# Will this change to a Trainium2 kernel pass its check?

The kernel runs 3 model parts in a row (f5, fnetb, gmlpl) on the 8 cores of one Trainium2 chip. It is written with Tile and Bass and kept as a source tree under src/, which a build step joins into one file. The check builds it, runs it in the instruction-level simulator with the race detector on, and compares the outputs with a reference. The source before the change passes.

## The change

~~~diff
--- a/src/f5/attention.py
+++ b/src/f5/attention.py
@@ -9,8 +9,8 @@
 def cols(q):
     return slice(q, 256, 2)
 class Attention:
-    def __init__(self, env, q, k, v, values):
-        self.env, self.nc, self.q, self.k, self.v, self.values = env, env.nc, q, k, v, values
+    def __init__(self, env, q, k, v):
+        self.env, self.nc, self.q, self.k, self.v = env, env.nc, q, k, v
         self.neg, self.rec = env.sb("neg_m", [128, 12]), env.sb("rec", [128, 2, 2, 1], F32)
         self.p = [env.sb(f"p{h}", [128, 6, C.T]) for h in range(2)]
         self.out = {g: env.sb(f"mix{g}", [128, 2, 128]) for g in range(3)}
@@ -50,7 +50,7 @@
             self.free[f"e{b}"] = self.weighed[unit] = s.mark("act", exp)
     def product(self, s, unit):
         (h, g), ps = UNITS[unit], self.o_ps[:, 0:260].rearrange("p (q h e) -> p q h e", q=2, h=2)
-        s.need("pe", self.weighed[unit], self.valued, self.free.get("o"))
+        s.need("pe", self.weighed[unit], self.free.get("o"))
         for j in range(2):
             for i in range(6):
                 mm = self.nc.tensor.matmul(ps[:, j, h, :], self.p[h][:, i, 256 * g:256 * g + 256][:, cols(j)], self.v[:, i, h, :], start=i == 0, stop=i == 5)
@@ -78,21 +78,14 @@
         env = self.env
         self.e_ps = [env.ps(f"e_ps{i}", 4 + i, (128, 2, 256)) for i in range(2)]
         self.m_ps, self.o_ps = env.ps("m_ps", 6, (1, 2, 128)), env.ps("o_ps", 7)
-        tiles = [*(t for head in self.q for t in head), *self.k, self.v, self.neg, self.rec, *self.p, *self.e_ps, self.m_ps, self.o_ps,
-                 "ident", "zeros", *self.values.tiles()]
+        tiles = [*(t for head in self.q for t in head), *self.k, self.v, self.neg, self.rec, *self.p, *self.e_ps, self.m_ps, self.o_ps, "ident", "zeros"]
         with Section(self.env, "attention", tiles) as s:
-            self.values.second(s, self.e_ps[1][:].rearrange("p a b -> p (a b)"))
             self.append(s, 0)
-            self.free["e1"] = self.values.take_second(s)
             for j in range(2):
                 self.maximum(s, 1, j)
             for unit in range(7):
                 if unit < 6:
                     self.weights(s, unit, (0, 2))
-                if unit == 0:
-                    turned, take = self.values.turn(s, self.o_ps[:])
-                    s.need("act", turned)
-                    self.free["o"] = self.valued = s.mark("act", take())
                 if unit < 4:
                     self.maximum(s, unit + 2, 0)
                 if unit == LAST_LATE + 1:
--- a/src/f5/block.py
+++ b/src/f5/block.py
@@ -1,12 +1,7 @@
 from src.common import ffn, norms, packed
-from src.common.cores import own_rows
 from src.common.env import ALU, BF
 from src.common.warm import warm
 from src.f5 import config as C
-def load_rows(env, group):
-    x = env.sb(f"x_{group.name}", [128, group.W])
-    env.stream.load(x, own_rows(x, env.ins["f5_x"], group.first, group.n_sets, env.pid, group.G))
-    return x
 def turn_mix(env, group, g, got, mixT, bank):
     nc, ps = env.nc, env.ps(f"got_ps{g}_{group.name}", bank, (128, 2, 128), BF)
     for q in range(2):
--- a/src/f5/config.py
+++ b/src/f5/config.py
@@ -21,21 +21,20 @@
 WUP = Blocks("wup", 8, HID, 1, "f5_mod", "f5_early")
 WDOWN = Blocks("wdown", 16, D, 4, "f5_front", "f5_early")
 WEIGHTS = [WO, WUP, WDOWN]
-BUFFERS = {"mod_rows": ([32, 512], F32), "mod_rest": ([32, 2, 512], F32), **{f"got{g}": ([128, 2, 128], BF) for g in range(3)},
+BUFFERS = {"mod_rows": ([32, 512], F32), **{f"xT{g}": ([128, 8, 256], BF) for g in (1, 2, 0)}, "mod_rest": ([32, 2, 512], F32), **{f"got{g}": ([128, 2, 128], BF) for g in range(3)},
            **{f"y{g}_all": ([128, 2, 768], BF) for g in (2, 1)}}
 REST_BUFFERS = {"y_early_all": ([128, 2, 1024], BF), "y_late_end": ([128, 4, 256], BF)}
 PLAN = [
     ("condr", 256, "start", "f5_front"), ("cond_t", 512, "start", "f5_front"), ("cond_s", 512, "start", "f5_front"),
     ("cond_c", 32, "start", "f5_qkv"), ("bmod", 2048, "start", "f5_qkv"), ("mod_mine", 2048, "start", "f5_front"),
-    ("mod_mine_b", 4096, "f5_mod", "f5_qkv"), ("vT0", 768, "f5_qkv", "f5_att"), ("vT1", 768, "f5_qkv", "f5_att"), ("mod_rows", 2048, "start", "f5_qkv"), ("mod_rest", 4096, "start", "f5_ffn"),
+    ("mod_mine_b", 4096, "f5_mod", "f5_qkv"), *((f"vT{_g}", 512, "f5_qkv", "f5_att") for _g in range(3)), ("mod_rows", 2048, "start", "f5_qkv"), ("mod_rest", 4096, "start", "f5_ffn"),
     ("mod_c", 32, "f5_mod", "f5_qkv"), ("mod1", 32, "f5_mod", "f5_qkv"), ("mod0", 32, "f5_mod", "f5_qkv"),
-    ("x_st0", 96, "start", "f5_qkv"), ("x_st1", 96, "start", "f5_qkv"), ("x_mv0", 32, "start", "f5_qkv"), ("x_mv1", 32, "start", "f5_qkv"),
-    ("xhat0", 2048, "x0", "f5_qkv"), ("xhat1", 2048, "x0", "f5_qkv"), ("xT0", 6144, "x0", "f5_att"), ("xT1", 6144, "x0", "f5_att"),
+    ("x_st", 96, "start", "f5_mod"), ("x_mv", 32, "start", "f5_mod"), ("x_own", 2048, "start", "f5_mod"), ("xhat", 2048, "start", "f5_mod"),
+    ("xT_own", 1536, "start", "f5_qkv"), *((f"xT{_g}", 4096, "start", "f5_qkv") for _g in range(3)),
     ("bqkv", 768, "start", "f5_qkv"), ("c_q", 32, "f5_mod", "f5_qkv"), ("c_k", 32, "f5_mod", "f5_qkv"), ("c_v", 32, "f5_mod", "f5_att"),
     ("cs", 768, "start", "f5_qkv"), ("csT", 1536, "f5_mod", "f5_qkv"), ("rope", 768, "f5_mod", "f5_qkv"),
     ("rope_f", 1536, "start", "f5_qkv"), ("cosT", 1536, "f5_mod", "f5_qkv"), ("sinT", 1536, "f5_mod", "f5_qkv"),
-    ("rope_c0", 768, "f5_qkv", "f5_qkv"), ("rope_c1", 768, "f5_qkv", "f5_qkv"),
-    ("rope_s0", 768, "f5_qkv", "f5_qkv"), ("rope_s1", 768, "f5_qkv", "f5_qkv"),
+    *((f"rope_{_n}{_i}", 512, "f5_qkv", "f5_qkv") for _n in "cs" for _i in range(2)),
     *((f"q_a{_h}{_g}", 512, "x1", "f5_att") for _h in range(2) for _g in range(3)),
     ("k_a0", 1536, "x1", "f5_att"), ("k_a1", 1536, "x1", "f5_att"),
     ("v_a", 1568, "x1", "f5_att"), ("neg_m", 32, "f5_att", "f5_att"),
@@ -44,14 +43,13 @@
 ]
 for _g, _b in ((LATE, "f5_ffn"), (EARLY, "f5_early")):
     _n, _w = _g.name, _g.W
-    PLAN += [(f"gate_a_{_n}", 4 * _w, "f5_att", _b), (f"gate_f_{_n}", 4 * _w, "f5_att", _b), (f"scale_{_n}", 4 * _w, "f5_att", _b), (f"shift_{_n}", 4 * _w, "f5_att", _b), (f"x_{_n}", 2 * _w, "f5_qkv" if _g is LATE else "f5_sent", _b),
+    PLAN += [(f"gate_a_{_n}", 4 * _w, "f5_att", _b), (f"gate_f_{_n}", 4 * _w, "f5_att", _b), (f"scale_{_n}", 4 * _w, "f5_att", _b), (f"shift_{_n}", 4 * _w, "f5_att", _b), (f"x_{_n}", 2 * _w, "f5_mod", _b),
              (f"mixT_{_n}", 16 * _g.rows, "f5_out", "f5_out" if _g is LATE else "f5_ffn"), (f"tmp_{_n}", 4 * _w, "f5_out", _b),
              (f"x1_{_n}", 4 * _w, "f5_out", _b), (f"h_{_n}", 2 * _w, "f5_out", _b),
              (f"y_{_n}", 2 * _w if _g is LATE else 2 * D, "f5_ffn", "gm_in")]
     PLAN += norms.plan(f"ln_{_n}", _g.G, "f5_out", _b) + ffn.plan(_n, _w, 2 * _w, "f5_out", _b)
 for _g in range(3):
     PLAN += [(f"mix{_g}", 512, "f5_att", "f5_out"), (f"got{_g}", 512, "start", "f5_out" if _g else "f5_ffn")]
-PLAN += [(f"x{_i}", 2048, "x0" if _i else "start", "f5_qkv") for _i in range(6)]
 PLAN += [(f"wmod{_m}", 2048, "start" if _m < 2 else "x0", "f5_mod" if _m < 2 else "f5_qkv") for _m in range(6)]
 PLAN += [(f"w{_n}", 2048, "x0", "f5_qkv") for _n in "kqv"] + [(f"w{_n}_m{_i}", 1024, "f5_qkv", "f5_att") for _n in "kqv" for _i in range(2)]
 for _w in WEIGHTS:
--- a/src/f5/front.py
+++ b/src/f5/front.py
@@ -1,31 +1,34 @@
+from concourse import bass
 from src.common import norms
+from src.common.cores import SET
 from src.common.env import ALU, BF
-from src.common.stream import SHORT
 from src.f5 import config as C
-def load(env, *tiles):
-    for i in tiles:
-        x = env.w.setdefault("x_tiles", {})[i] = env.sb(f"x{i}", [128, C.D])
-        env.stream.load(x, [(x[:], env.ins["f5_x"][128 * i:128 * i + 128, :])], run=SHORT if i >= 2 else None)
-class Front:
-    def __init__(self, env, xT):
-        self.env, self.xT, self.mv = env, xT, {}
-        self.st = [env.fp(f"x_st{i}", [128, 3, 6]) for i in range(2)]
-        for tile in self.st:
-            norms.floor(env.nc, tile[:, 2, :], C.EPS * C.D)
-    def measure(self, i):
-        nc, x, st = self.env.nc, self.env.w["x_tiles"][i], self.st[i % 2]
-        for u in range(2):
-            nc.vector.bn_stats(st[:, u, :], x[:, 512 * u:512 * u + 512])
-        mv = self.mv[i] = self.env.fp(f"x_mv{i % 2}", [128, 2])
-        nc.vector.bn_aggr(mv[:], st[:].rearrange("p a b -> p (a b)"))
-        norms.rstd(self.env, mv[:, 1:2])
-    def turn(self, i):
-        env, nc, mv = self.env, self.env.nc, self.mv[i]
-        xhat = env.sb(f"xhat{i % 2}", [128, C.D])
-        nc.vector.tensor_scalar(xhat[:], env.w["x_tiles"][i][:], mv[:, 0:1], mv[:, 1:2], ALU.subtract, ALU.mult)
-        ps = env.ps("x_t", 2 + i % 2, (128, 8, 128), BF)
-        for k in range(8):
-            nc.tensor.transpose(ps[:, k, :], xhat[:, k:C.D:8], env.consts.ident[:])
-        at = 128 * (i % 3)
-        nc.scalar.copy(self.xT[i // 3][:, :, at:at + 128], ps[:])
+SETS = (1, 2, 0)
+def load(env):
+    x = env.sb("x_own", [96, C.D])
+    view = env.ins["f5_x"].rearrange("(g s) c -> g s c", s=256)[:, bass.ds(env.pid * SET, SET), :]
+    env.stream.load(x, [(x[SET * j:SET * j + SET, :], view[g]) for j, g in enumerate(SETS)])
+    return x
+def send(env, ex, x):
+    nc, st, mv = env.nc, env.fp("x_st", [96, 3, 6]), env.fp("x_mv", [96, 2])
+    norms.floor(nc, st[:, 2, :], C.EPS * C.D)
+    for u in range(2):
+        nc.vector.bn_stats(st[:, u, :], x[:, 512 * u:512 * u + 512])
+    nc.vector.bn_aggr(mv[:], st[:].rearrange("p a b -> p (a b)"))
+    norms.rstd(env, mv[:, 1:2])
+    xhat, own, ps = env.sb("xhat", [96, C.D]), env.sb("xT_own", [128, 3, 8, SET]), env.ps("x_t", 2, (128, 8, 96), BF)
+    nc.vector.tensor_scalar(xhat[:], x[:], mv[:, 0:1], mv[:, 1:2], ALU.subtract, ALU.mult)
+    for k in range(8):
+        nc.tensor.transpose(ps[:, k, :], xhat[:, k:C.D:8], env.consts.ident[0:96, 0:96])
+    for part in (slice(0, 1), slice(1, 3)):
+        taken = nc.vector.tensor_copy(own[:, part], ps[:].rearrange("p k (j i) -> p j k i", i=SET)[:, part])
+        for j in range(part.start, part.stop):
+            ex.gather(f"xT{SETS[j]}", own[:, j].rearrange("p k i -> p (k i)"), "R p f -> S p R f")
+    return taken
+def keep(env, x):
+    for group, lo in ((C.LATE, 0), (C.EARLY, 64)):
+        out = env.w[f"own_{group.name}"] = env.sb(f"x_{group.name}", [128, group.W])
+        n, w = group.rows, group.W
+        for g in range(group.G):
+            env.nc.scalar.copy(out[n * g:n * g + n, :], x[lo:lo + n, w * g:w * g + w])
 
--- a/src/f5/layer.py
+++ b/src/f5/layer.py
@@ -9,77 +9,61 @@
 from src.f5 import block, config as C, front, modulation, qkv, rope
 BIASES = {"bo": "f5_b_o", "bup": "f5_b_up", "bdown": "f5_b_down"}
 HEAD = [
-    ("start", "x", lambda env: front.load(env, 0)), ("start", "cond", modulation.load), ("start", "bmod", modulation.load_bias),
-    ("x0", "m", lambda env: modulation.load_weights(env, 1)), ("x0", "x", lambda env: front.load(env, 1)),
-    ("x0", "m", lambda env: modulation.load_weights(env, 0)), ("x0", "x", lambda env: front.load(env, 2)),
-    ("x1", "x", lambda env: front.load(env, 3)), ("x1", "rope", rope.load), ("x1", "k", lambda env: qkv.load(env, "k")),
-    ("x1", "x", lambda env: front.load(env, 4)), ("x1", "q", lambda env: qkv.load(env, "q")), ("x1", "x", lambda env: front.load(env, 5)),
-    ("x1", "v", lambda env: qkv.load(env, "v")), ("x1", "bqkv", qkv.load_bias), ("x1", "m", lambda env: modulation.load_weights(env, 2, 5, 3, 4)),
-    *C.WO.entries("f5_w_o"),
+    ("start", "cond", modulation.load), ("start", "bmod", modulation.load_bias), ("start", "m", lambda env: modulation.load_weights(env, 1, 0)),
+    ("start", "x_own", front.load), *(("x0", n, lambda env, n=n: qkv.load(env, n)) for n in "kqv"), ("x0", "rope", rope.load), ("x0", "bqkv", qkv.load_bias),
+    ("x1", "m", lambda env: modulation.load_weights(env, 2, 5, 3, 4)), *C.WO.entries("f5_w_o"),
 ]
 def loads(rows, tables):
-    own = [(stage, f"own_{g.name}", lambda env, g=g: block.load_rows(env, g)) for stage, g in (("f5_qkv", C.LATE), ("f5_out", C.EARLY))]
     picks = ("f5_mod", "picks", lambda env: env.consts.load_picks(env))
     return [C.WUP.some("f5_w_up", (0, 1)), C.WUP.some("f5_w_up", (2, 3)), *rows[:8], picks, *tables, C.WUP.some("f5_w_up", (4, 5)),
-            C.WUP.some("f5_w_up", (6, 7)), *rows[8:], own[0], C.WDOWN.some("f5_w_down", (0,)), C.WDOWN.some("f5_w_down", (1,), run=SHORT), C.WDOWN.some("f5_w_down", (2, 3), "f5_sent"), own[1]]
+            C.WUP.some("f5_w_up", (6, 7)), *rows[8:], C.WDOWN.some("f5_w_down", (0,)), C.WDOWN.some("f5_w_down", (1,), run=SHORT), C.WDOWN.some("f5_w_down", (2, 3), "f5_sent")]
 def head(env, ex, heads):
     w = env.w
     q, k, v = heads
+    warm(env, 6, 6)
     qkv.fill(env, heads)
-    xT = [env.sb(f"xT{u}", [128, 8, 384]) for u in range(2)]
-    norm = front.Front(env, xT)
-    sc = modulation.silu_column(env, w["cond"], lambda: norm.measure(0))
+    sc = modulation.silu_column(env, w["cond"], lambda: None)
     product = modulation.Product(env, "mod_ps", 1, modulation.FIRST, turned=True)
     product.bias(w["bmod"])
     product.one(1)
-    mine, taken = modulation.first(env, product, sc, w["wmod"])
-    rows = modulation.send(ex, mine)
+    rows = modulation.send(ex, modulation.first(env, product, sc, w["wmod"]))
+    taken = front.send(env, ex, w["x_own"])
     env.stream.hold(taken)
     for name in ("x1", "f5_mod"):
         env.enter(name)
-    tables = rope.tables(env, *w["rope"])
     rest = modulation.Rest(env, w["bmod"])
-    warm(env, 2, 6)
-    norm.measure(1)
-    norm.turn(0)
-    warm(env, 4, 6)
-    norm.measure(2)
-    norm.turn(1)
-    warm(env, 3, 6)
-    norm.measure(3)
-    next(tables)
-    gain = modulation.gain_and_shift(env, rows)
-    next(gain)
-    norm.turn(2)
-    g1, m0 = run_to_end(gain)
-    tables = run_to_end(tables)
-    wk = qkv.scale(env, "k", g1)
-    projection = qkv.Projection(env, xT, *tables)
-    k0 = projection.begin(wk, 0, 384)
-    norm.turn(3)
-    norm.measure(4)
+    tables = run_to_end(rope.tables(env, *w["rope"]))
+    front.keep(env, w["x_own"])
+    warm(env, 10, 6)
+    g1, m0 = run_to_end(modulation.gain_and_shift(env, rows))
+    wk, wq = (qkv.scale(env, name, g1) for name in "kq")
+    wv = qkv.scale(env, "v", g1, by_act=True)
     ck, cq, cv = (qkv.column(env, name, w["bqkv"], m0, 1) for name in "kqv")
-    wq = qkv.scale(env, "q", g1)
-    norm.turn(4)
-    q0 = projection.begin(wq, 0, 256)
-    norm.measure(5)
-    projection.end(k0, ck, k)
-    norm.turn(5)
-    values = qkv.Values(env, xT, v, qkv.scale(env, "v", g1, by_act=True), cv)
-    q1 = projection.begin(wq, 256, 512)
-    projection.end(q0, cq, q)
+    warm(env, 8, 7)
+    xT = {g: ex[f"xT{g}"] for g in front.SETS}
+    projection, values = qkv.Projection(env, xT, *tables), qkv.Values(env, xT, v, wv, cv)
+    k1 = projection.begin(wk, 1)
+    q1 = projection.begin(wq, 1)
+    projection.end(k1, ck, k)
+    k2 = projection.begin(wk, 2)
+    projection.end(q1, cq, q)
+    values.project(1, 2)
+    k0 = projection.begin(wk, 0)
+    projection.end(k2, ck, k)
     for name in ("f5_front", "f5_qkv"):
         env.enter(name)
-    values.first(2)
-    k1 = projection.begin(wk, 384, 768)
-    projection.end(q1, cq, q)
+    q2 = projection.begin(wq, 2)
+    projection.end(k0, ck, k)
+    values.project(2, 2)
     rest.weights(sc, w["wmod"])
     rest.take(env)
-    q2 = projection.begin(wq, 512, 768)
-    projection.end(k1, ck, k)
+    q0 = projection.begin(wq, 0)
+    projection.end(q2, cq, q)
     rest = rest.send(env, ex)
-    attention = Attention(env, *heads, values)
-    projection.end(q2, cq, q, attention.start)
+    attention = Attention(env, *heads)
+    values.project(0, 4)
+    projection.end(q0, cq, q, attention.start)
+    values.turn(7)
     env.consts.pick(env)
     return attention, rest
 def run(env, ex):
--- a/src/f5/modulation.py
+++ b/src/f5/modulation.py
@@ -12,7 +12,7 @@
 def load_weights(env, *vectors):
     for m in vectors:
         w = env.w.setdefault("wmod", {})[m] = env.sb(f"wmod{m}", [128, 1024])
-        env.stream.load(w, [(w[:], env.ins["f5_w_mod"][:, 1024 * m:1024 * m + 1024])])
+        env.stream.load(w, [(w[:], env.ins["f5_w_mod"][:, 1024 * m:1024 * m + 1024])], env.nc.scalar if m in FIRST else None)
 def silu_column(env, cond, meanwhile):
     nc, k = env.nc, env.consts
     t, s = env.fp("cond_t", [1, 128]), env.fp("cond_s", [1, 128])
@@ -49,7 +49,8 @@
 def first(env, product, sc, w):
     product.weights(sc, w)
     mine = env.fp("mod_mine", [128, 512])
-    return mine, env.nc.scalar.copy(mine[:], product.ps[:])
+    env.nc.scalar.copy(mine[:], product.ps[:])
+    return mine
 def send(ex, mine):
     return ex.gather("mod_rows", mine[0:128:32, :], "R j c -> S (R j) c")
 class Rest:
--- a/src/f5/qkv.py
+++ b/src/f5/qkv.py
@@ -32,54 +32,42 @@
         env.nc.vector.memset(tile[64:128, :], 0.0)
     for tile in k:
         env.nc.gpsimd.memset(tile[64:65, :], 1.0)
+def project(nc, ps, w, xT):
+    out, x = ps[:, 0:256].rearrange("p (r i) -> p r i", r=8), xT[:].rearrange("p r (k i) -> p k r i", k=8)
+    for k in range(8):
+        mm = nc.tensor.matmul(out, w[k // 4][:, k % 4, :], x[:, k], start=k == 0, stop=k == 7)
+    return mm
 class Values:
     def __init__(self, env, xT, v, w, col):
         self.env, self.xT, self.v, self.w, self.col = env, xT, v, w, col
-        self.turned = [env.sb(f"vT{u}", [128, 384]) for u in range(2)]
-    def project(self, ps, u):
-        for k in range(8):
-            mm = self.env.nc.tensor.matmul(ps[:, 0:384], self.w[k // 4][:, k % 4, :], self.xT[u][:, k, :], start=k == 0, stop=k == 7)
-        return mm, lambda: self.env.nc.scalar.activation(self.turned[u][:], ps[:, 0:384], ACT.Identity, bias=self.col[:])
-    def first(self, bank):
-        self.project(self.env.ps("v_ps", bank), 0)[1]()
-    def tiles(self):
-        return [self.xT[1], self.v, *self.w, self.col, *self.turned]
-    def second(self, s, ps):
-        mm, self.take = self.project(ps, 1)
-        self.multiplied = s.mark("pe", mm)
-    def take_second(self, s):
-        s.need("act", self.multiplied)
-        self.taken = s.mark("act", self.take())
-        return self.taken
-    def turn(self, s, ps):
-        s.need("pe", self.taken)
-        ps = ps.bitcast(BF)[:, 0:768].rearrange("p (i n) -> p i n", i=6)
+        self.turned = [env.sb(f"vT{g}", [128, 256]) for g in range(3)]
+    def project(self, g, bank):
+        ps = self.env.ps(f"v_ps{g}", bank)
+        project(self.env.nc, ps, self.w, self.xT[g])
+        self.env.nc.scalar.activation(self.turned[g][:], ps[:, 0:256], ACT.Identity, bias=self.col[:])
+    def turn(self, bank):
+        ps = self.env.ps("v_t", bank, (128, 6, 128), BF)
         for i in range(6):
-            mm = self.env.nc.tensor.transpose(ps[:, i, :], self.turned[i // 3][:, 128 * (i % 3):128 * (i % 3) + 128], self.env.consts.ident[:])
-        return s.mark("pe", mm), lambda: self.env.nc.scalar.copy(self.v[:, :, :, 0:64], ps.rearrange("p i (h e) -> p i h e", h=2))
+            self.env.nc.tensor.transpose(ps[:, i, :], self.turned[i // 2][:, 128 * (i % 2):128 * (i % 2) + 128], self.env.consts.ident[:])
+        self.env.nc.scalar.copy(self.v[:, :, :, 0:64], ps[:].rearrange("p i (h e) -> p i h e", h=2))
 class Projection:
     def __init__(self, env, xT, cosT, sinT, rope):
         self.env, self.nc, self.xT, self.tables, self.rope, self.n = env, env.nc, xT, (cosT, sinT), rope, 0
-    def begin(self, w, lo, hi):
+    def begin(self, w, g):
         i, self.n = self.n % 2, self.n + 1
-        nc, ps, at = self.nc, self.env.ps(f"qk_ps{i}", 5 + i), lo
-        while at < hi:
-            u, first = divmod(at, 384)
-            size = min(384 - first, hi - at)
-            for k in range(8):
-                nc.tensor.matmul(ps[:, at - lo:at - lo + size], w[k // 4][:, k % 4, :], self.xT[u][:, k, first:first + size], start=k == 0, stop=k == 7)
-            at += size
-        return i, ps, lo, hi
+        ps = self.env.ps(f"qk_ps{i}", 5 + i)
+        project(self.nc, ps, w, self.xT[g])
+        return i, ps, g
     def end(self, begun, col, out, meanwhile=lambda: None):
-        i, ps, lo, hi = begun
-        nc, n, ps2 = self.nc, hi - lo, self.env.ps(f"rot_ps{i}", (7, 3)[i])
-        parts = [self.env.sb(f"rope_{name}{i}", [128, 384]) for name in "cs"]
+        i, ps, g = begun
+        nc, ps2 = self.nc, self.env.ps(f"rot_ps{i}", (3, 7)[i])
+        parts = [self.env.sb(f"rope_{name}{i}", [128, 256]) for name in "cs"]
         for part, table in zip(parts, self.tables):
-            nc.vector.scalar_tensor_tensor(part[:, 0:n], ps[:, 0:n], col[:], table[:, lo:hi], ALU.add, ALU.mult)
+            nc.vector.scalar_tensor_tensor(part[:], ps[:, 0:256], col[:], table[:, 256 * g:256 * g + 256], ALU.add, ALU.mult)
         meanwhile()
-        nc.tensor.matmul(ps2[:, 0:n], self.env.consts.ident[:], parts[0][:, 0:n], start=True, stop=False)
-        nc.tensor.matmul(ps2[:, 0:n], self.rope[:, 0:128], parts[1][:, 0:n], start=False, stop=True)
+        nc.tensor.matmul(ps2[:, 0:256], self.env.consts.ident[:], parts[0][:], start=True, stop=False)
+        nc.tensor.matmul(ps2[:, 0:256], self.rope[:, 0:128], parts[1][:], start=False, stop=True)
         for h in range(2):
-            rows = out[h][lo // 256][0:64, :] if isinstance(out[h], list) else out[h][0:64, lo:hi]
-            nc.scalar.copy(rows, ps2[64 * h:64 * h + 64, 0:n])
+            rows = out[h][g][0:64, :] if isinstance(out[h], list) else out[h][0:64, 256 * g:256 * g + 256]
+            nc.scalar.copy(rows, ps2[64 * h:64 * h + 64, 0:256])
 
~~~

## Review

The change replaces local loading of all of x with a load of own rows and a gather of transposed rows. Which files does the source tree hold, so that the exchange, memory plan and section code can be found?

~~~text
$ wc -l src/*
     1 src/NAME
   206 src/build.py
    54 src/common/arena.py
    59 src/common/consts.py
     8 src/common/cores.py
    23 src/common/env.py
    42 src/common/exchange.py
    88 src/common/ffn.py
    50 src/common/norms.py
     6 src/common/order.py
    36 src/common/packed.py
    56 src/common/section.py
    85 src/common/split.py
    92 src/common/stream.py
     9 src/common/warm.py
   114 src/f5/attention.py
    58 src/f5/block.py
    58 src/f5/config.py
    30 src/f5/front.py
   141 src/f5/layer.py
   100 src/f5/modulation.py
    84 src/f5/qkv.py
    35 src/f5/rope.py
    39 src/fnetb/config.py
    35 src/fnetb/ffn.py
    34 src/fnetb/layer.py
    45 src/fnetb/mixing.py
    27 src/fnetb/tables.py
    26 src/gmlpl/config.py
    22 src/gmlpl/enter.py
    32 src/gmlpl/layer.py
    23 src/gmlpl/leave.py
    68 src/gmlpl/spatial.py
    68 src/gmlpl/tables.py
     8 src/main.py
    86 src/schedule.py
  1948 total
~~~

The listing shows src/common/exchange.py with 42 lines, which should hold the gather. How does gather place its buffers, count its semaphores and index the buffer that is read?

~~~text
$ cat -n src/common/exchange.py | sed -n '1,42p'
1	from contextlib import contextmanager
2	from src.common.cores import ALL
3	class Round:
4	    def __init__(self, env, cc, buffers):
5	        self.env, self.cc, self.buffers = env, cc, buffers
6	        self.sems, self.sent, self.landed = dict(zip(buffers, cc.sems)), {}, {}
7	    def __getitem__(self, name):
8	        return self.buffers[name]
9	    def _send(self, name, transfers, how, sizes):
10	        self.sent[name] = sum(self.cc.remote_dma_broadcast_einops(out, in_, remote_sem=self.sems[name], sizes=sizes or None, **{how: pattern})
11	                  for out, in_, pattern in transfers)
12	    def land(self, name, first=False):
13	        buf = self.buffers[name]
14	        self.landed[name] = self.cc.wait_inc(self.sems[name], self.sent[name], acquire=[buf[:]], block_collective=first)
15	        return buf
16	    def send(self, name, in_, pattern, **sizes):
17	        self._send(name, [(self.buffers[name][:], in_, pattern)], "repeat", sizes)
18	    def gather(self, name, in_, pattern, **sizes):
19	        self.send(name, in_, pattern, **sizes)
20	        return self.land(name)
21	    def send_packed(self, name, tile, n, w, sets=(0,), lo=0):
22	        buf, moves = self.buffers[name], []
23	        hi = lo + buf.shape[2]
24	        for i, s in enumerate(sets):
25	            for piece in range(lo // w, -(-hi // w)):
26	                a, b, at = max(lo, w * piece), min(hi, w * piece + w), n * piece + 32 * s
27	                moves.append((buf[:, 2 * i:2 * i + 2, a - lo:b - lo], tile[at:at + 32, a - w * piece:b - w * piece], "R (p q) c -> S (R p) q c"))
28	        self._send(name, moves, "repeat", {"p": 16})
29	    def gather_packed(self, name, *args):
30	        self.send_packed(name, *args)
31	        return self.land(name)
32	    def scatter(self, name, in_, first=False):
33	        flat = lambda t: t.rearrange("p a b -> p (a b)") if len(t.shape) == 3 else t
34	        self._send(name, [(flat(self.buffers[name][:]), flat(in_), "R (S p) f -> S (R p) f")], "rearrange", {})
35	        return self.land(name, first)
36	    def scatter_parts(self, name, parts, first=False):
37	        return [self.scatter(f"{name}q{q}", part[:], first and part is parts[-1]) for q, part in enumerate(parts)]
38	@contextmanager
39	def round_of(env, shapes):
40	    buffers = {name: env.sb(name, *spec) for name, spec in shapes.items()}
41	    with env.tc.collective(replica_groups=ALL, shared_outs=[b[:] for b in buffers.values()], sems=len(buffers)) as cc:
42	        yield Round(env, cc, buffers)
~~~

The listing shows src/common/arena.py with 54 lines. How are tiles placed in memory, and by which stages does a tile start and end its life?

~~~text
$ cat -n src/common/arena.py | sed -n '1,54p'
1	import random
2	from concourse import mybir
3	ALIGN = 32
4	BANK = 2048
5	SEEDS = 60
6	def haste(placed, at, size, a, b):
7	    cost = 0
8	    for lo, hi, x, y in placed:
9	        if lo < at + size and at < hi:
10	            gap = a - y if y < a else x - b
11	            cost += {1: 8, 2: 3, 3: 1}.get(gap, 0)
12	    return cost
13	def fit(plan, stages, order, limit):
14	    placed, out, total = [], {}, 0
15	    for i in order:
16	        name, size, first, last = plan[i]
17	        a, b = stages.index(first), stages.index(last)
18	        size, at = -(-size // ALIGN) * ALIGN, 0
19	        for lo, hi, x, y in sorted(placed):
20	            if x <= b and a <= y and lo < at + size and at < hi:
21	                at = hi
22	        if at + size > limit:
23	            return None
24	        total += haste(placed, at, size, a, b)
25	        placed.append((at, at + size, a, b))
26	        out[name] = at
27	    return total, out
28	def solve(plan, stages, limit):
29	    assert len({e[0] for e in plan}) == len(plan), "two entries share a name"
30	    assert all(stages.index(a) <= stages.index(b) for _, _, a, b in plan), "an entry ends before it starts"
31	    fits = []
32	    for seed in range(SEEDS):
33	        rnd = random.Random(seed)
34	        weight = [e[1] * (1 + (0.5 * rnd.random() if seed else 0)) for e in plan]
35	        fits.append(fit(plan, stages, sorted(range(len(plan)), key=lambda i: -weight[i]), limit))
36	    fits = [f for f in fits if f]
37	    assert fits, f"no fit within {limit}; bytes per stage: {peaks(plan, stages)}"
38	    return min(fits, key=lambda f: f[0])[1]
39	def peaks(plan, stages):
40	    return {s: sum(size for _, size, a, b in plan if stages.index(a) <= i <= stages.index(b)) for i, s in enumerate(stages)}
41	class Arena:
42	    def __init__(self, sbuf, psum, plan, stages, limit):
43	        self.sbuf, self.psum = sbuf, psum
44	        self.offsets = solve(plan, stages, limit)
45	        self.sizes = {name: size for name, size, _, _ in plan}
46	    def tile(self, name, shape, dtype):
47	        words = 1
48	        for n in shape[1:]:
49	            words *= n
50	        size = words * mybir.dt.size(dtype)
51	        assert size <= self.sizes[name], f"{name}: {size} bytes, {self.sizes[name]} planned"
52	        return self.sbuf.tile(shape, dtype, name=name, offset=self.offsets[name])
53	    def bank(self, name, first, shape=(128, 512), dtype=mybir.dt.float32):
54	        return self.psum.tile(list(shape), dtype, name=name, offset=first * BANK)
~~~

The listing shows src/f5/config.py with 58 lines, holding the memory plan the change edits. Which sizes and stages do its entries give?

~~~text
$ cat -n src/f5/config.py | sed -n '1,58p'
1	from src.common import ffn, norms
2	from src.common.cores import EIGHT
3	from src.common.env import BF, F32
4	from src.common.stream import Blocks
5	T, D, HID, HEADS, DH = 768, 1024, 2048, 2, 64
6	EPS = 1e-6
7	SHARDS = {
8	    "f5_cond": (None, EIGHT), "f5_w_mod": (EIGHT, None),
9	    "f5_w_q": (None, EIGHT), "f5_w_k": (None, EIGHT), "f5_w_v": (None, EIGHT),
10	    "f5_b_q": (EIGHT,), "f5_b_k": (EIGHT,), "f5_b_v": (EIGHT,),
11	}
12	class Group:
13	    def __init__(self, name, first, n_sets):
14	        self.name, self.first, self.n_sets = name, first, n_sets
15	        self.slots = 2 * n_sets
16	        self.rows = 32 * n_sets
17	        self.G = 128 // self.rows
18	        self.W = D // self.G
19	LATE, EARLY = Group("late", 1, 2), Group("early", 0, 1)
20	WO = Blocks("wo", 8, D, 4, "f5_mod", "f5_ffn")
21	WUP = Blocks("wup", 8, HID, 1, "f5_mod", "f5_early")
22	WDOWN = Blocks("wdown", 16, D, 4, "f5_front", "f5_early")
23	WEIGHTS = [WO, WUP, WDOWN]
24	BUFFERS = {"mod_rows": ([32, 512], F32), "mod_rest": ([32, 2, 512], F32), **{f"got{g}": ([128, 2, 128], BF) for g in range(3)},
25	           **{f"y{g}_all": ([128, 2, 768], BF) for g in (2, 1)}}
26	REST_BUFFERS = {"y_early_all": ([128, 2, 1024], BF), "y_late_end": ([128, 4, 256], BF)}
27	PLAN = [
28	    ("condr", 256, "start", "f5_front"), ("cond_t", 512, "start", "f5_front"), ("cond_s", 512, "start", "f5_front"),
29	    ("cond_c", 32, "start", "f5_qkv"), ("bmod", 2048, "start", "f5_qkv"), ("mod_mine", 2048, "start", "f5_front"),
30	    ("mod_mine_b", 4096, "f5_mod", "f5_qkv"), ("vT0", 768, "f5_qkv", "f5_att"), ("vT1", 768, "f5_qkv", "f5_att"), ("mod_rows", 2048, "start", "f5_qkv"), ("mod_rest", 4096, "start", "f5_ffn"),
31	    ("mod_c", 32, "f5_mod", "f5_qkv"), ("mod1", 32, "f5_mod", "f5_qkv"), ("mod0", 32, "f5_mod", "f5_qkv"),
32	    ("x_st0", 96, "start", "f5_qkv"), ("x_st1", 96, "start", "f5_qkv"), ("x_mv0", 32, "start", "f5_qkv"), ("x_mv1", 32, "start", "f5_qkv"),
33	    ("xhat0", 2048, "x0", "f5_qkv"), ("xhat1", 2048, "x0", "f5_qkv"), ("xT0", 6144, "x0", "f5_att"), ("xT1", 6144, "x0", "f5_att"),
34	    ("bqkv", 768, "start", "f5_qkv"), ("c_q", 32, "f5_mod", "f5_qkv"), ("c_k", 32, "f5_mod", "f5_qkv"), ("c_v", 32, "f5_mod", "f5_att"),
35	    ("cs", 768, "start", "f5_qkv"), ("csT", 1536, "f5_mod", "f5_qkv"), ("rope", 768, "f5_mod", "f5_qkv"),
36	    ("rope_f", 1536, "start", "f5_qkv"), ("cosT", 1536, "f5_mod", "f5_qkv"), ("sinT", 1536, "f5_mod", "f5_qkv"),
37	    ("rope_c0", 768, "f5_qkv", "f5_qkv"), ("rope_c1", 768, "f5_qkv", "f5_qkv"),
38	    ("rope_s0", 768, "f5_qkv", "f5_qkv"), ("rope_s1", 768, "f5_qkv", "f5_qkv"),
39	    *((f"q_a{_h}{_g}", 512, "x1", "f5_att") for _h in range(2) for _g in range(3)),
40	    ("k_a0", 1536, "x1", "f5_att"), ("k_a1", 1536, "x1", "f5_att"),
41	    ("v_a", 1568, "x1", "f5_att"), ("neg_m", 32, "f5_att", "f5_att"),
42	    ("p0", 9216, "f5_att", "f5_att"), ("p1", 9216, "f5_att", "f5_att"), ("rec", 64, "f5_att", "f5_att"),
43	    ("y1_all", 3072, "start", "gm_in"), ("y2_all", 3072, "start", "gm_in"), ("y_late_end", 2048, "fn1_mix", "gm_in"), ("y_early_all", 4096, "fn1_mix", "gm_in"),
44	]
45	for _g, _b in ((LATE, "f5_ffn"), (EARLY, "f5_early")):
46	    _n, _w = _g.name, _g.W
47	    PLAN += [(f"gate_a_{_n}", 4 * _w, "f5_att", _b), (f"gate_f_{_n}", 4 * _w, "f5_att", _b), (f"scale_{_n}", 4 * _w, "f5_att", _b), (f"shift_{_n}", 4 * _w, "f5_att", _b), (f"x_{_n}", 2 * _w, "f5_qkv" if _g is LATE else "f5_sent", _b),
48	             (f"mixT_{_n}", 16 * _g.rows, "f5_out", "f5_out" if _g is LATE else "f5_ffn"), (f"tmp_{_n}", 4 * _w, "f5_out", _b),
49	             (f"x1_{_n}", 4 * _w, "f5_out", _b), (f"h_{_n}", 2 * _w, "f5_out", _b),
50	             (f"y_{_n}", 2 * _w if _g is LATE else 2 * D, "f5_ffn", "gm_in")]
51	    PLAN += norms.plan(f"ln_{_n}", _g.G, "f5_out", _b) + ffn.plan(_n, _w, 2 * _w, "f5_out", _b)
52	for _g in range(3):
53	    PLAN += [(f"mix{_g}", 512, "f5_att", "f5_out"), (f"got{_g}", 512, "start", "f5_out" if _g else "f5_ffn")]
54	PLAN += [(f"x{_i}", 2048, "x0" if _i else "start", "f5_qkv") for _i in range(6)]
55	PLAN += [(f"wmod{_m}", 2048, "start" if _m < 2 else "x0", "f5_mod" if _m < 2 else "f5_qkv") for _m in range(6)]
56	PLAN += [(f"w{_n}", 2048, "x0", "f5_qkv") for _n in "kqv"] + [(f"w{_n}_m{_i}", 1024, "f5_qkv", "f5_att") for _n in "kqv" for _i in range(2)]
57	for _w in WEIGHTS:
58	    PLAN += _w.plan()
~~~

Exchange lines 6 to 15 show one semaphore per named buffer; arena lines 42 to 54 place tiles by plan and bank. Which banks does attention take, and does start take bank 7, where rot_ps1 is?

~~~text
$ cat -n src/f5/attention.py | sed -n '1,80p'
1	from concourse import mybir
2	from src.common.env import ACT, ALU, F32
3	from src.common.section import Section
4	from src.common.warm import fill
5	from src.f5 import config as C
6	UNITS = [(h, g) for g in (1, 2, 0) for h in range(2)]
7	BUSY = {4: 0, 5: 1, 6: 2}
8	LAST_LATE = 3
9	def cols(q):
10	    return slice(q, 256, 2)
11	class Attention:
12	    def __init__(self, env, q, k, v, values):
13	        self.env, self.nc, self.q, self.k, self.v, self.values = env, env.nc, q, k, v, values
14	        self.neg, self.rec = env.sb("neg_m", [128, 12]), env.sb("rec", [128, 2, 2, 1], F32)
15	        self.p = [env.sb(f"p{h}", [128, 6, C.T]) for h in range(2)]
16	        self.out = {g: env.sb(f"mix{g}", [128, 2, 128]) for g in range(3)}
17	        self.s_ps = [env.ps(f"s_ps{i}", 2 * i, (128, 2, 512)) for i in range(2)]
18	        self.free = {}
19	        self.maxed, self.rowed, self.weighed, self.multiplied = {}, {}, {}, {}
20	        self.exps = 0
21	    def maximum(self, s, unit, j):
22	        (h, g), ps = UNITS[unit], self.s_ps[j]
23	        s.need("pe", self.free.get(f"s{j}"))
24	        for u in range(2):
25	            mm = self.nc.tensor.matmul(ps[:, u, 0:384], self.q[h][g][:, cols(j)], self.k[h][:, 384 * u:384 * u + 384], start=True, stop=True)
26	        s.need("dve", s.mark("pe", mm))
27	        at = 2 * unit + j
28	        red = self.nc.vector.tensor_reduce(self.neg[:, at:at + 1], ps[:, :, 0:384], mybir.AxisListType.XY, ALU.max, negate=True)
29	        self.free[f"s{j}"] = self.maxed[unit, j] = s.mark("dve", red)
30	    def append(self, s, unit):
31	        h, g = UNITS[unit]
32	        s.need("pe", self.maxed.get((unit, 0)), self.maxed.get((unit, 1)), self.free.get("m"))
33	        for j in range(2):
34	            mm = self.nc.tensor.matmul(self.m_ps[:, j, :], self.neg[:, 2 * unit + j:2 * unit + j + 1], self.env.consts.ident[:], start=True, stop=True)
35	        s.need("act", s.mark("pe", mm))
36	        row = self.q[h][g][64:65, :].rearrange("a (p q) -> a q p", q=2)
37	        self.free["m"] = self.rowed[unit] = s.mark("act", self.nc.scalar.copy(row, self.m_ps[:]))
38	    def weights(self, s, unit, tiles):
39	        h, g = UNITS[unit]
40	        tokens = slice(256 * g, 256 * g + 256)
41	        for i in tiles:
42	            b = self.exps % 2
43	            self.exps += 1
44	            s.need("pe", self.rowed[unit], self.free.get(f"e{b}"))
45	            for j in range(2):
46	                r = slice(128 * (i + j), 128 * (i + j) + 128)
47	                mm = self.nc.tensor.matmul(self.e_ps[b][:, j, :], self.k[h][:, r], self.q[h][g][:], start=True, stop=True)
48	            s.need("act", s.mark("pe", mm))
49	            exp = self.nc.scalar.activation(self.p[h][:, i:i + 2, tokens], self.e_ps[b][:], ACT.Exp, scale=0.125)
50	            self.free[f"e{b}"] = self.weighed[unit] = s.mark("act", exp)
51	    def product(self, s, unit):
52	        (h, g), ps = UNITS[unit], self.o_ps[:, 0:260].rearrange("p (q h e) -> p q h e", q=2, h=2)
53	        s.need("pe", self.weighed[unit], self.valued, self.free.get("o"))
54	        for j in range(2):
55	            for i in range(6):
56	                mm = self.nc.tensor.matmul(ps[:, j, h, :], self.p[h][:, i, 256 * g:256 * g + 256][:, cols(j)], self.v[:, i, h, :], start=i == 0, stop=i == 5)
57	        self.multiplied[unit] = s.mark("pe", mm)
58	    def finish(self, s, unit, out):
59	        ps = self.o_ps[:, 0:260].rearrange("p (q h e) -> p q h e", q=2, h=2)
60	        s.need("dve", self.multiplied[unit])
61	        s.need("dve", s.mark("dve", self.nc.vector.reciprocal(self.rec[:], ps[:, :, :, 64:65])))
62	        rec = self.rec[:].to_broadcast([128, 2, 2, 64])
63	        div = self.nc.vector.tensor_tensor(out[:].rearrange("p q (h e) -> p q h e", h=2), ps[:, :, :, 0:64], rec, ALU.mult)
64	        self.free["o"] = s.mark("dve", div)
65	        s.ready(self.free["o"], out)
66	    def close(self, s, unit):
67	        self.product(s, unit)
68	        h, g = UNITS[unit]
69	        if h == 1:
70	            self.finish(s, unit, self.out[g])
71	    def start(self):
72	        h, g = UNITS[0]
73	        with Section(self.env, "attention_0", [self.q[h][g], self.k[h], self.neg, *self.s_ps]) as s:
74	            for j in range(2):
75	                self.maximum(s, 0, j)
76	        self.free, self.maxed = {}, {}
77	    def run(self):
78	        env = self.env
79	        self.e_ps = [env.ps(f"e_ps{i}", 4 + i, (128, 2, 256)) for i in range(2)]
80	        self.m_ps, self.o_ps = env.ps("m_ps", 6, (1, 2, 128)), env.ps("o_ps", 7)
~~~

Attention builds on Section from src/common/section.py. How do marks, needs and the tile list order the engines, and do they cover the tile v once values leave the section?

~~~text
$ cat -n src/common/section.py | sed -n '1,56p'
1	from src.common.stream import Blocks, Row
2	SETS = 3
3	def claim(env, act, dve):
4	    env.nc.scalar.copy(act, env.consts.zeros[0:1, 0:1])
5	    env.nc.vector.memset(dve, 0.0)
6	class Section:
7	    def __init__(self, env, name, tiles):
8	        self.env, self.nc, self.name, self.tiles = env, env.nc, name, []
9	        for tile in tiles:
10	            self.touch(tile)
11	        if not hasattr(env, "section_sems"):
12	            env.section_sems = [{e: env.tc.alloc_semaphore(f"sec{i}_{e}") for e in ("pe", "act", "dve")} for i in range(SETS)]
13	            env.sections = 0
14	        self.sems = env.section_sems[env.sections % SETS]
15	        env.sections += 1
16	        self.engines = {"pe": env.nc.tensor, "act": env.nc.scalar, "dve": env.nc.vector}
17	        self.marked = dict.fromkeys(self.sems, 0)
18	        self.seen = {e: dict.fromkeys(self.sems, 0) for e in self.sems}
19	        self.done = {}
20	    def __enter__(self):
21	        self.guard = self.env.tc.tile_critical(name=self.name, done=self.done)
22	        self.guard.__enter__()
23	        return self
24	    def __exit__(self, *error):
25	        for engine, n in self.marked.items():
26	            if n and not error[0]:
27	                self.done.setdefault((self.sems[engine], n), []).extend(t[:] for t in self.tiles)
28	        return self.guard.__exit__(*error)
29	    def touch(self, used):
30	        if isinstance(used, str):
31	            used = [getattr(self.env.consts, used)]
32	        elif isinstance(used, Row):
33	            used = [used.tile, self.env.consts.ones]
34	        elif isinstance(used, Blocks):
35	            used = used.tiles
36	        else:
37	            used = [used]
38	        self.tiles += [tile for tile in used if all(tile is not t for t in self.tiles)]
39	    def mark(self, engine, instruction):
40	        instruction.then_inc(self.sems[engine], 1)
41	        self.marked[engine] += 1
42	        return engine, self.marked[engine]
43	    def need(self, engine, *tokens):
44	        latest = {}
45	        for token in tokens:
46	            if token is not None:
47	                latest[token[0]] = max(latest.get(token[0], 0), token[1])
48	        for source, value in latest.items():
49	            if self.seen[engine][source] < value:
50	                self.engines[engine].wait_ge(self.sems[source], value)
51	                self.seen[engine][source] = value
52	    def last(self, engine):
53	        return engine, self.marked[engine]
54	    def ready(self, token, *tiles):
55	        tiles = [t for tile in tiles for t in (tile.tiles if isinstance(tile, Blocks) else [tile])]
56	        self.done.setdefault((self.sems[token[0]], token[1]), []).extend(t[:] for t in tiles)
~~~

The change edits modulation.py so that first returns the tile alone and the weight loads of the vectors in FIRST go to the scalar queue. Which banks, engines and exchanges does this file use?

~~~text
$ cat -n src/f5/modulation.py | sed -n '1,80p'
1	from concourse import mybir
2	from src.common.env import ACT, ALU, BF
3	FIRST, REST = (1, 0), ((2, 5), (3, 4))
4	def load(env):
5	    cond = env.sb("condr", [1, 128])
6	    env.stream.load(cond, [(cond[:], env.ins["f5_cond"][:, :])], env.nc.scalar)
7	    return cond
8	def load_bias(env):
9	    b = env.sb("bmod", [6, 1024])
10	    env.stream.load(b, [(b[:], env.ins["f5_b_mod"].rearrange("(m n) -> m n", m=6))], env.nc.scalar)
11	    return b
12	def load_weights(env, *vectors):
13	    for m in vectors:
14	        w = env.w.setdefault("wmod", {})[m] = env.sb(f"wmod{m}", [128, 1024])
15	        env.stream.load(w, [(w[:], env.ins["f5_w_mod"][:, 1024 * m:1024 * m + 1024])])
16	def silu_column(env, cond, meanwhile):
17	    nc, k = env.nc, env.consts
18	    t, s = env.fp("cond_t", [1, 128]), env.fp("cond_s", [1, 128])
19	    nc.scalar.activation(t[:], cond[:], ACT.Tanh, scale=0.5)
20	    k.cast(env)
21	    nc.vector.scalar_tensor_tensor(s[:], t[:], 1.0, cond[:], ALU.add, ALU.mult)
22	    meanwhile()
23	    turned = env.ps("mod_t", 0, (128, 1))
24	    nc.tensor.transpose(turned[:], s[:], k.ident_f[0:1, 0:1])
25	    sc = env.sb("cond_c", [128, 1])
26	    nc.scalar.mul(sc[:], turned[:], 0.5)
27	    return sc
28	def cut(tile, half, turned):
29	    if turned:
30	        return tile.rearrange("q (p h k) -> q h p k", p=128, h=2)[:, half]
31	    return tile[:, 512 * half:512 * half + 512]
32	class Product:
33	    def __init__(self, env, name, bank, which, turned=False):
34	        self.nc, self.which, self.turned = env.nc, which, turned
35	        self.ps, self.eighth, self.ones = env.ps(name, bank), env.consts.eighth, env.consts.ones
36	    def add(self, left, right, start):
37	        for j in range(4):
38	            out = self.ps[32 * j:32 * j + 32, :]
39	            out = out.rearrange("q (p k) -> q p k", k=4) if self.turned else out
40	            self.nc.tensor.matmul(out, left(self.which[j // 2]), cut(right(j // 2), j % 2, self.turned), start=start, stop=not start)
41	    def bias(self, b):
42	        self.add(lambda m: self.eighth[:, m:m + 1].to_broadcast([6, 32]), lambda i: b[:], True)
43	    def one(self, m):
44	        for j in range(4):
45	            if self.which[j // 2] == m:
46	                self.nc.tensor.matmul(self.ps[32 * j:32 * j + 32, :], self.eighth[0:1, 0:1].to_broadcast([1, 32]), self.ones[0:1, :], start=False, stop=False)
47	    def weights(self, sc, w):
48	        self.add(lambda m: sc[:].to_broadcast([128, 32]), lambda i: w[self.which[i]][:], False)
49	def first(env, product, sc, w):
50	    product.weights(sc, w)
51	    mine = env.fp("mod_mine", [128, 512])
52	    return mine, env.nc.scalar.copy(mine[:], product.ps[:])
53	def send(ex, mine):
54	    return ex.gather("mod_rows", mine[0:128:32, :], "R j c -> S (R j) c")
55	class Rest:
56	    def __init__(self, env, b):
57	        self.products = [Product(env, f"mod_ps_{i}", (4, 0)[i], which) for i, which in enumerate(REST)]
58	        for product in self.products:
59	            product.bias(b)
60	            product.one(4)
61	    def weights(self, sc, w):
62	        for product in self.products:
63	            product.weights(sc, w)
64	    def take(self, env):
65	        self.mine = env.fp("mod_mine_b", [128, 2, 512])
66	        for i, product in enumerate(self.products):
67	            env.nc.scalar.copy(pair(self.mine, i)[0], product.ps[:])
68	    def send(self, env, ex):
69	        for i, product in enumerate(self.products):
70	            high, low = pair(self.mine, i)
71	            env.nc.vector.tensor_tensor(low, product.ps[:], high, ALU.subtract)
72	        return ex.gather("mod_rest", self.mine[0:128:32, :, :], "R j b c -> S (R j) b c")
73	def pair(tile, i):
74	    both = tile[:, i, :].bitcast(BF)
75	    return both[:, 0:512], both[:, 512:1024]
76	def gain_and_shift(env, rows):
77	    nc, ps = env.nc, env.ps("mod_c_ps", 1, (128, 4, 32))
78	    for k in range(4):
79	        nc.tensor.transpose(ps[:, k, :], rows[:, k:512:4], env.consts.ident_f[0:32, 0:32])
80	    yield
~~~

Attention lines 17, 79 and 80 place tiles over banks 0 to 7, with start on s_ps in banks 0 to 3, so rot_ps1 in bank 7 is clear of it; section.py guards listed tiles. Do the columns of cosT from rope.tables follow tokens?

~~~text
$ cat -n src/f5/rope.py | sed -n '1,35p'
1	import numpy as np
2	from src.common.env import BF
3	from src.f5 import config as C
4	def load(env):
5	    nc = env.nc
6	    m = np.zeros((128, 384), np.float32)
7	    for i in range(64):
8	        m[2 * i + 1, 2 * i], m[2 * i, 2 * i + 1] = -1.0, 1.0
9	    for e in range(128):
10	        m[(e % 64) // 2, 128 + e] = 1.0
11	        m[32 + (e % 64) // 2, 256 + e] = 1.0
12	    cs = env.sb("cs", [128, 2, 6, 32])
13	    env.stream.load(cs, [(cs[:, i], env.ins[name].rearrange("(p i) c -> p i c", i=6)) for i, name in enumerate(("f5_cos", "f5_sin"))])
14	    full, picks = env.fp("rope_f", [128, 384]), nc.inline_tensor(m, name="rope_picks")
15	    env.stream.load(full, [(full[:, 0:128], picks[:, 0:128]), (full[0:64, 128:384], picks[0:64, 128:384])])
16	    return full, cs
17	def tables(env, full, cs):
18	    nc = env.nc
19	    rope = env.sb("rope", [128, 384])
20	    nc.scalar.copy(rope[:, 0:128], full[:, 0:128])
21	    nc.scalar.copy(rope[0:64, 128:384], full[0:64, 128:384])
22	    ps = env.ps("cs_t", 5, (64, 6, 128), BF)
23	    for i in range(6):
24	        for j in range(2):
25	            nc.tensor.transpose(ps[32 * j:32 * j + 32, i, :], cs[:, j, i, :], env.consts.ident[:])
26	    csT = env.sb("csT", [64, C.T])
27	    nc.scalar.copy(csT[:].rearrange("c (p i) -> c p i", i=6), ps[:].rearrange("c i p -> c p i"))
28	    yield
29	    out = [env.sb(name, [128, C.T]) for name in ("cosT", "sinT")]
30	    for i in range(2):
31	        for u in range(2):
32	            ps = env.ps(f"cs_{i}{u}", (6, 7, 1, 3)[2 * i + u])
33	            nc.tensor.matmul(ps[:, 0:384], rope[0:64, 128 + 128 * i:256 + 128 * i], csT[:, 384 * u:384 * u + 384], start=True, stop=True)
34	            nc.scalar.copy(out[i][:, 384 * u:384 * u + 384], ps[:, 0:384])
35	    return out[0], out[1], rope
~~~

Sections rest on tile_critical with done, and exchanges on collective and wait_inc. Which lines of the docs describe these?

~~~text
$ grep -rnE 'tile_critical|wait_inc|block_collective|shared_outs|done=' docs
(library or docs, not printed)
~~~

The grep pointed to docs/trainium-docs/programming-models/02-tile.md, lines 86 to 160, on tiles hit by other cores and on sections. What are a section's entry waits?

~~~text
$ cat -n docs/trainium-docs/programming-models/02-tile.md | sed -n '66,118p'
(library or docs, not printed)
~~~

The same file, lines 140 to 160, describes the form with done that section uses. How are entry waits handled when done is given?

~~~text
$ cat -n docs/trainium-docs/programming-models/02-tile.md | sed -n '134,166p'
(library or docs, not printed)
~~~

Exchange line 14 passes first as block_collective, and lines 32 to 37 hand first on to it. Where in src/ is it set, and which other buffers and sends share the first round with the three new ones?

~~~text
$ grep -rnE 'first=True|scatter_parts|_BUFFERS|, True\)|"x[0-9T]|x_tiles|own_early|own_late|load_rows|ex\.(send|gather|scatter)|round_of' src
src/gmlpl/layer.py:14:    begun, every = spatial.begin(env, b, folded.rows), ex.land("h_all", first=True)
src/gmlpl/layer.py:17:    ex.send("side_got", row[:], "R s t -> S (R s) t")
src/gmlpl/layer.py:25:    got = ex.land("side_got", first=True)
src/gmlpl/leave.py:11:    return ex.scatter_parts("gm_got", parts)
src/gmlpl/leave.py:20:        every.append(ex.gather_packed(f"out{h}_all", y[:, 512 * h:512 * h + 512], 32, 512))
src/gmlpl/enter.py:22:    ex.send_packed("h_all", h, 32, C.INPUT)
src/schedule.py:4:from src.common.exchange import round_of
src/schedule.py:11:STAGES = ["start", "x0", "x1", "f5_mod", "f5_front", "f5_qkv", "f5_att", "f5_sent", "f5_out", "f5_norm", "f5_ffn",
src/schedule.py:25:            with round_of(env, {**f5_config.BUFFERS, **fnetb_config.FIRST_BUFFERS}) as ex:
src/schedule.py:27:                env.enter("x0")
src/schedule.py:36:                begun, landed = mixing.begin(env, 1, x[0], x[1][0]), ex.landed["x1_all1"]
src/schedule.py:39:            with round_of(env, {**f5_config.REST_BUFFERS, **fnetb_config.LAST_BUFFERS, **gmlpl_config.BUFFERS}) as ex:
src/common/exchange.py:36:    def scatter_parts(self, name, parts, first=False):
src/common/exchange.py:39:def round_of(env, shapes):
src/fnetb/config.py:17:FIRST_BUFFERS = {f"{name}{g}": GATHERED for g in (1, 0) for name in ("m0_all", "x1_all")}
src/fnetb/config.py:18:LAST_BUFFERS = {f"{name}{g}": GATHERED for g in (1, 0) for name in ("m1_all", "y1_all")}
src/fnetb/config.py:19:FIRST_BUFFERS |= {f"m0_got{g}q{q}": ([128, D], BF) for g in (1, 0) for q in range(2)}
src/fnetb/config.py:20:LAST_BUFFERS |= {f"m1_got{g}q{q}": ([128, D], BF) for g in (1, 0) for q in range(2)}
src/fnetb/config.py:37:    PLAN += [(f"x1_all{_g}", 3072, "start", "fn1_mix"), (f"fn0{_g}_rows", 1536, "fn0_ffn", "f5_early"), (f"fn1{_g}_rows", 1536, "fn1_ffn", "end"), (f"y1_all{_g}", 3072, "fn1_mix", "end")]
src/fnetb/ffn.py:7:    every = ex.gather_packed(f"m{sub}_all{g}", x1, 64, C.W, (g,))
src/fnetb/ffn.py:11:    got = ex.scatter_parts(f"m{sub}_got{g}", parts, first=sub == g == 1)
src/fnetb/ffn.py:27:        yield ex.gather_packed(f"x1_all{g}", rows, 32, C.D)
src/fnetb/ffn.py:33:        ex.gather_packed(f"y1_all{g}", rows, 32, C.D)
src/build.py:173:                m.visit(n, [], True)
src/f5/config.py:26:REST_BUFFERS = {"y_early_all": ([128, 2, 1024], BF), "y_late_end": ([128, 4, 256], BF)}
src/f5/config.py:33:    ("xhat0", 2048, "x0", "f5_qkv"), ("xhat1", 2048, "x0", "f5_qkv"), ("xT0", 6144, "x0", "f5_att"), ("xT1", 6144, "x0", "f5_att"),
src/f5/config.py:39:    *((f"q_a{_h}{_g}", 512, "x1", "f5_att") for _h in range(2) for _g in range(3)),
src/f5/config.py:40:    ("k_a0", 1536, "x1", "f5_att"), ("k_a1", 1536, "x1", "f5_att"),
src/f5/config.py:41:    ("v_a", 1568, "x1", "f5_att"), ("neg_m", 32, "f5_att", "f5_att"),
src/f5/config.py:49:             (f"x1_{_n}", 4 * _w, "f5_out", _b), (f"h_{_n}", 2 * _w, "f5_out", _b),
src/f5/config.py:54:PLAN += [(f"x{_i}", 2048, "x0" if _i else "start", "f5_qkv") for _i in range(6)]
src/f5/config.py:55:PLAN += [(f"wmod{_m}", 2048, "start" if _m < 2 else "x0", "f5_mod" if _m < 2 else "f5_qkv") for _m in range(6)]
src/f5/config.py:56:PLAN += [(f"w{_n}", 2048, "x0", "f5_qkv") for _n in "kqv"] + [(f"w{_n}_m{_i}", 1024, "f5_qkv", "f5_att") for _n in "kqv" for _i in range(2)]
src/f5/layer.py:13:    ("x0", "m", lambda env: modulation.load_weights(env, 1)), ("x0", "x", lambda env: front.load(env, 1)),
src/f5/layer.py:14:    ("x0", "m", lambda env: modulation.load_weights(env, 0)), ("x0", "x", lambda env: front.load(env, 2)),
src/f5/layer.py:15:    ("x1", "x", lambda env: front.load(env, 3)), ("x1", "rope", rope.load), ("x1", "k", lambda env: qkv.load(env, "k")),
src/f5/layer.py:16:    ("x1", "x", lambda env: front.load(env, 4)), ("x1", "q", lambda env: qkv.load(env, "q")), ("x1", "x", lambda env: front.load(env, 5)),
src/f5/layer.py:17:    ("x1", "v", lambda env: qkv.load(env, "v")), ("x1", "bqkv", qkv.load_bias), ("x1", "m", lambda env: modulation.load_weights(env, 2, 5, 3, 4)),
src/f5/layer.py:21:    own = [(stage, f"own_{g.name}", lambda env, g=g: block.load_rows(env, g)) for stage, g in (("f5_qkv", C.LATE), ("f5_out", C.EARLY))]
src/f5/layer.py:29:    xT = [env.sb(f"xT{u}", [128, 8, 384]) for u in range(2)]
(54 lines in all)
~~~

The first round holds 7 f5 buffers at config lines 24 and 25 plus 8 of fnetb, 15 in all; the change adds 3 for 18. The limit on slots stays open: 18 slots in round one against an unread maximum. The addresses computed by Arena were not worked out either. Does the changed kernel pass the check?

## Verdict

1. The change normalises 96 own rows per core and gathers xT1, xT2, xT0; values leave the attention section.
2. Layout: token 256g+32R+i comes from the view in front.load, the (j i) split and the "S p R f" gather; project reads (r, i) in that order, and cosT columns follow tokens. The layout is consistent.
3. Arrival: exchange.py lines 12 to 15 wait on one semaphore per buffer and acquire it; shared_outs at line 41 lists it. Peers cannot mix counts.
4. Banks: s_ps takes 0 to 3, the last rot_ps1 takes 7 and qk_ps1 6, so start is clear of them. v_ps0 in bank 4 follows the last read of mod_ps_0 in rest.send.
5. valued: the vT turn and copy into v are now ordinary Tile work before the section, which lists v; 02-tile.md says that with done= Tile orders each instruction of the body after the earlier accesses to what it reads or writes.
6. Lifetimes: Attention places p0, p1 and neg_m before project(0) reads xT0 and end reads rope. p is written in run, later. neg_m is written in start; its overlap with rope is open, likely absent.
7. Open: 18 slots (10 plus 8) against the unread maximum. This weighs most; likely within it. Memory fit is likely too, since x0 to x5 leave.

Forecast: passes.

## The check

~~~text
tile_stack_f5_fnetb_gmlpl.py: 34 modules, 1739 lines
Relative error of output 0 in the simulator: 2.361e-03
Relative error of output 1 in the simulator: 4.540e-03
Relative error of output 2 in the simulator: 6.138e-03
1 passed
~~~

## What the pass rests on

The check passed, with relative errors of 2.361e-03, 4.540e-03 and 6.138e-03. The slot limit and the overlap with neg_m did not stop it. If the three xT buffers are sent without the landing of exchange.py line 14, what does the check report?

In front.send each gather of xT1, xT2 and xT0 ends in land, whose wait_inc acquires the buffer, so that the matmuls of project read it only after the rows of all 8 cores have arrived. With send in place of gather the transfers stay the same, but nothing makes the tensor engine wait for the writes of the other cores. The first matmuls on xT1 should then be unordered with these remote writes, and the race detector or the check on unwritten bytes should stop the run.

~~~diff
--- a/src/f5/front.py
+++ b/src/f5/front.py
@@ -23,7 +23,7 @@
     for part in (slice(0, 1), slice(1, 3)):
         taken = nc.vector.tensor_copy(own[:, part], ps[:].rearrange("p k (j i) -> p j k i", i=SET)[:, part])
         for j in range(part.start, part.stop):
-            ex.gather(f"xT{SETS[j]}", own[:, j].rearrange("p k i -> p (k i)"), "R p f -> S p R f")
+            ex.send(f"xT{SETS[j]}", own[:, j].rearrange("p k i -> p (k i)"), "R p f -> S p R f")
     return taken
 def keep(env, x):
     for group, lo in ((C.LATE, 0), (C.EARLY, 64)):
~~~

Likely a data race: the build succeeds, and the run stops with a RaceCondition between a remote write into an xT buffer and a matmul of the tensor engine that reads it.

~~~text
tile_stack_f5_fnetb_gmlpl.py: 34 modules, 1739 lines
E   concourse.tile_slot_turns.TwoHolders: two holders share a slot of the ring of collective semaphores, or a kept semaphore: I-2191, InstRemoteDMABroadcastHostgenTriggerAnt from src/common/exchange.py:10 uses it while I-279, InstRemoteDMABroadcastHostgenTriggerAnt from src/common/exchange.py:10 counts on it or has left its count. Wait for it by wait_inc or KeptSemaphore.wait before it is taken again (take_collective_slots also takes) or, for a slot, raise collective_sem_count
1 failed
~~~

## Why

The changed kernel passed with each gather of xT1, xT2 and xT0 in src/f5/front.py ending in land of src/common/exchange.py, whose wait_inc names the buffer's semaphore, the count sent and the buffer. With send in place of these gathers the check stopped with TwoHolders: broadcast I-2191 used a semaphore that broadcast I-279 counted on or had left its count on. So the landings matter to the reuse of semaphores; the runs do not isolate their effect on the reads in project.

The verdict was right. The try slipped where it took the missing landing for a fault of the reads alone and forecast a RaceCondition: the message asks for a wait before the semaphore is taken again.

In these runs, the kernel held where each sent buffer was also landed, and failed where three were sent without landing.

Read before the verdict: src/common/exchange.py:1-42, src/common/arena.py:1-54, src/f5/config.py:1-58, src/f5/attention.py:1-80, src/common/section.py:1-56, src/f5/modulation.py:1-80, src/f5/rope.py:1-35, docs/trainium-docs/programming-models/02-tile.md:66-118, docs/trainium-docs/programming-models/02-tile.md:134-166.
